# Will this change to a Trainium2 kernel pass its check?

The kernel runs 3 model parts in a row (gptneo, difft, gpt2xl) on the 8 cores of one Trainium2 chip. It is written with Tile and Bass and kept as a source tree under src/, which a build step joins into one file. The check builds it, runs it in the instruction-level simulator with the race detector on, and compares the outputs with a reference. The source before the change passes.

## The change

~~~diff
--- a/src/common/exchange.py
+++ b/src/common/exchange.py
@@ -1,7 +1,6 @@
 from contextlib import contextmanager
 from src.common.types import GROUPS
-RING = 8
-IN_FLIGHT = 2
+STEPS, SENDS = 8, 14
 class Exchange:
     def __init__(self, mesh, name, tiles):
         self.mesh, self.name, self.tiles, self.waited, self.arrived, self.got = mesh, name, tiles, False, {}, {}
@@ -14,7 +13,6 @@
         mesh.first = False
     def _send(self, piece, send, **pattern):
         mesh, tile = self.mesh, self.tiles[piece]
-        mesh.retire()
         arrived = mesh.ctx.tc.alloc_semaphore(f"got_{self.name}_{piece}", fresh=True)
         slot = mesh.slot()
         local = mesh.sent[slot]
@@ -25,7 +23,7 @@
         self.waited, self.arrived[piece] = True, (arrived, go.ins.remote_sem_inc())
         self.got[piece] = self.arrived[piece]
         mesh.counts[slot] += go.ins.local_sem_inc()
-        mesh.flying.append((mesh.phase, f"{self.name}_{piece}", slot, mesh.counts[slot], send))
+        mesh.flying.append((mesh.phase, f"{self.name}_{piece}", local, mesh.counts[slot], send))
     def scatter(self, piece, send):
         self._send(piece, send, rearrange="R p S f -> S p R f")
     def gather(self, piece, send):
@@ -36,18 +34,19 @@
             self.mesh.await_(engine, f"{self.name}_{piece}", sem, count, tile)
 class Mesh:
     def __init__(self, ctx):
-        self.ctx, self.first, self.count, self.phase, self.flying, self.owed = ctx, True, 0, 0, [], []
+        self.ctx, self.first, self.count, self.phase, self.flying = ctx, True, 0, 0, []
         self.signals, self.signalled = 0, ctx.tc.alloc_semaphore("signalled")
-        self.ring = [ctx.tc.alloc_semaphore(f"step_{i}") for i in range(RING)]
-        self.sent, self.counts, self.sends = [ctx.tc.alloc_semaphore(f"sent_{i}") for i in range(RING)], [0] * RING, 0
+        self.ring = [ctx.tc.alloc_semaphore(f"step_{i}") for i in range(STEPS)]
+        self.sent, self.counts, self.sends = [ctx.tc.alloc_semaphore(f"sent_{i}") for i in range(SENDS)], [0] * SENDS, 0
     def _step(self):
         self.count += 1
-        return self.ring[self.count % RING]
+        return self.ring[self.count % STEPS]
     def slot(self):
         self.sends += 1
-        while any(f[2] == self.sends % RING for f in self.flying):
-            self.retire(len(self.flying) - 1)
-        return self.sends % RING
+        slot = self.sends % SENDS
+        while any(f[2] is self.sent[slot] for f in self.flying):
+            self.retire(1)
+        return slot
     @contextmanager
     def section(self, name, tensors):
         step = self._step()
@@ -59,18 +58,17 @@
         with self.ctx.tc.tile_critical(name=f"wait_{name}", done={(step, 1): [tensor]}):
             engine.clobber_nop([engine.lower_ap(tensor)])
             engine.wait_ge(sem, count).then_inc(step, 1)
-    def retire(self, keep=IN_FLIGHT):
-        while self.flying and (len(self.flying) > keep or self.flying[0][0] < self.phase):
-            _, name, slot, count, send = self.flying.pop(0)
-            self.await_(self.ctx.nc.gpsimd, f"sent_{name}", self.sent[slot], count, send)
+    def retire(self, count):
+        for _, name, sem, total, send in self.flying[:count]:
+            self.await_(self.ctx.nc.gpsimd, f"sent_{name}", sem, total, send)
+        del self.flying[:count]
     def next_phase(self):
-        self.retire(len(self.flying))
+        self.retire(sum(f[0] < self.phase for f in self.flying))
         self.phase += 1
     def close(self):
-        self.retire(0)
+        self.retire(len(self.flying))
         with self.section("close", []):
-            for sem, count in (*self.owed, (self.signalled, self.signals)):
-                self.ctx.nc.gpsimd.wait_ge(sem, count)
+            self.ctx.nc.gpsimd.wait_ge(self.signalled, self.signals)
     def open(self, name, tiles):
         return Exchange(self, name.replace(".", "_"), tiles)
 
--- a/src/common/order.py
+++ b/src/common/order.py
@@ -21,4 +21,6 @@
         if next(stage, None) is None:
             return
         yield True
+def lazily(make):
+    yield from make()
 
--- a/src/common/rank0.py
+++ b/src/common/rank0.py
@@ -19,6 +19,6 @@
             rank, target, engines = route(arm)
             for recv, rows in blocks:
                 nc.gpsimd.remote_dma(recv[rank, :, :], rows, arrived, local, pid=target.pnc, routing_id=target.rid, dma_engine_mask=engines)
-    mesh.owed.append((local, ENGINES * len(blocks)))
+    mesh.flying += [(mesh.phase, f"{name}_{n}", local, ENGINES * len(blocks), rows) for n, (_, rows) in enumerate(blocks)]
     return arrived, CORES * ENGINES * len(blocks)
 
--- a/src/difft/config.py
+++ b/src/difft/config.py
@@ -9,7 +9,7 @@
     return OWN * len(CHUNKS[c])
 def first_slot(c):
     return OWN if c == "a" else 0
-_AT = {"a": dict(rd0="d.fa", h01="g.db", o1="d.fa", dn1="d.qb", mid1="d.fa", h0="g.ub", qkv="g.ub", att="g.db", o="g.db", mid="g.db", up="d.fa", dn="d.fa", fin="d.qb", out="x.a", out1="end"),
+_AT = {"a": dict(rd0="d.fa", h01="g.db", o1="d.fa", dn1="d.qb", mid1="d.fa", h0="g.ub", qkv="g.ub", att="g.db", o="g.db", mid="g.db", up="d.fa", dn="d.fa", fin="d.qb", out="d.qb", out1="d.ab"),
        "b": dict(rd0="d.ub", h01="d.qb", o1="x.a", dn1="x.f", mid1="d.ub", h0="d.fa", qkv="d.qb", att="d.qb", o="d.ab", mid="x.a", up="d.ub", dn="d.db", fin="x.f", out="end", out1="end")}
 def _per_chunk(name, size, first, last):
     return {f"d.{name}.{c}": (size(c), _AT[c].get(first, first), _AT[c].get(last, last)) for c in CHUNKS}
--- a/src/difft/qkv.py
+++ b/src/difft/qkv.py
@@ -30,15 +30,22 @@
         for j in range(len(CHUNKS[c])):
             out = rows[:, k0:k1, j * 128 : (j + 1) * 128].rearrange("p k (r i) -> p r k i", r=8)
             (nc.vector.tensor_copy if (j + p) % 2 else nc.scalar.copy)(out=out, in_=view[:, :, :, j * OWN : (j + 1) * OWN])
+    turned = []
+    def turn_last():
+        j, g, heads = turned.pop()
+        view = turn(ctx, [heads[:, h, :] for h in range(4)], 128, E)
+        evac(ctx, qT[:, :, j * 128 : (j + 1) * 128], view[:, 0:2, :], scale=SCALE)
+        evac(ctx, a["d.kT"][:, :, g * 128 : (g + 1) * 128], view[:, 2:4, :])
     for j, g in enumerate(CHUNKS[c]):
         def done(col, bank):
             if col:
                 evac(ctx, a["d.v"][:, g, :], bank)
-                return
-            turned = rotate(ctx, g, bank)
-            view = turn(ctx, [turned[:, h, :] for h in range(4)], 128, E)
-            evac(ctx, qT[:, :, j * 128 : (j + 1) * 128], view[:, 0:2, :], scale=SCALE)
-            evac(ctx, a["d.kT"][:, :, g * 128 : (g + 1) * 128], view[:, 2:4, :])
-        yield from tokens_still(ctx, lambda k: rows[:, k, j * 128 : (j + 1) * 128], 128, range(KD), [(0, 2 * VE, "mm"), (2 * VE, VE, "at")],
-                     lambda k, col: ctx.dw["qkv"](k)[:, col : col + (VE if col else 2 * VE)], done)
+            else:
+                turned.append((j, g, rotate(ctx, g, bank)))
+        for n, _ in enumerate(tokens_still(ctx, lambda k: rows[:, k, j * 128 : (j + 1) * 128], 128, range(KD), [(0, 2 * VE, "mm"), (2 * VE, VE, "at")],
+                                           lambda k, col: ctx.dw["qkv"](k)[:, col : col + (VE if col else 2 * VE)], done)):
+            if n == 0 and j:
+                turn_last()
+            yield True
+    turn_last()
 
--- a/src/gpt2xl/config.py
+++ b/src/gpt2xl/config.py
@@ -8,7 +8,7 @@
 SLOTS = KD * OWN
 BUFFERS = {
     "x.wqkv": (KD * 3 * QKV * 2, "d.qb", "x.a"),
-    "x.wo": (2 * D * 2, "d.qb", "x.a"),
+    "x.wo": (2 * D * 2, "d.ab", "x.a"),
     "x.wup": (KD * HID * 2, "d.ub", "x.f"),
     "x.wdn": (KF * D * 2, "d.ub", "x.f"),
     "x.cols": (91 * 4, "g.qa", "end"),
@@ -37,7 +37,7 @@
     "x.rd": (8 * SLOTS * 2, "d.db", "end"),
     "x.y": (SLOTS * 2, "end", "end"),
     "x.rows": (D * 2, "end", "end"),
-    "x.all": (8 * D * 2, "end", "end"),
+    "x.all": (8 * D * 2, "x.f", "end"),
 }
 EXCHANGES = {
     "x.h0": ("tokens", "x.hs", "x.h", KD, OWN, 1),
--- a/src/gpt2xl/ffn.py
+++ b/src/gpt2xl/ffn.py
@@ -18,16 +18,18 @@
 def down(ctx):
     w, hid, rows = ctx.xw["dn"], ctx.arena["x.hid"], dict(blocks(HID))
     yield from partial(ctx, "x.d", range(KF), lambda k, d, n: w(k)[:, d * 128 : d * 128 + n], lambda k: hid[0 : rows[k], k, :])
+def open_rows(ctx):
+    every = ctx.arena.new("x.all", [OWN, 8, D], BF16)
+    ctx.ex["x.all"] = ctx.mesh.open("x.all", [every])
 def finish(ctx):
     a, nc, n = ctx.arena, ctx.nc, OWN
-    y, rows, every = a.new("x.y", [128, KD, n], BF16), a.new("x.rows", [n, D], BF16), a.new("x.all", [n, 8, D], BF16)
-    exchange = ctx.mesh.open("x.all", [every])
+    y, rows, every = a.new("x.y", [128, KD, n], BF16), a.new("x.rows", [n, D], BF16), a["x.all"]
     yield from ctx.ex["x.d"].sums(y)
     nc.vector.tensor_add(out=y[:], in0=y[:], in1=a["x.x1"][:])
     for d0, d1 in ((0, 8), (8, 12)):
         evac(ctx, rows[:, d0 * 128 : d1 * 128].rearrange("p (b r) -> p b r", r=128), turn(ctx, [y[:, d, :] for d in range(d0, d1)], 128, n))
     evac(ctx, rows[:, 1536:D], turn(ctx, [y[0:64, 12, :]], 64, n)[:, 0, :])
-    exchange.gather(0, rows[:])
-    exchange.wait(nc.sync, 0)
+    ctx.ex["x.all"].gather(0, rows[:])
+    ctx.ex["x.all"].wait(nc.sync, 0)
     nc.sync.dma_start(out=ctx.outs[2].rearrange("(r j) d -> j r d", j=n), in_=every[:, 0:OWNERS, :])
 
--- a/src/gpt2xl/load.py
+++ b/src/gpt2xl/load.py
@@ -10,8 +10,6 @@
     ctx.xw = w
     w["qkv"] = Panels(ctx, "x.wqkv", D, 3 * QKV, 7, BF16)
     w["qkv"].load(ctx.stream, [(slice(j * QKV, (j + 1) * QKV), ins[f"gpt2xl_w_{n}"][:, ctx.mine(192, QKV)]) for j, n in enumerate(("q", "k", "v"))])
-    w["o"] = Panels(ctx, "x.wo", QKV, D, 2, BF16)
-    w["o"].load(ctx.stream, [(slice(0, D), ins["gpt2xl_w_o"][ctx.mine(192, QKV), :])])
 def weights2(ctx):
     w = ctx.xw
     w["up"] = Panels(ctx, "x.wup", D, HID, 7, BF16)
@@ -42,8 +40,12 @@
     for n, raw in enumerate(ctx.x_raw):
         for pair in range(2):
             bank = turn(ctx, [raw[:, j, 2 * pair : 2 * pair + 2, :].rearrange("p h e -> p (h e)") for j in range(STAGE)], 128, 128)
-            evac(ctx, kT[:, pair, n * STAGE : (n + 1) * STAGE, 0:PAST], bank, on="act")
+            evac(ctx, kT[:, pair, n * STAGE : (n + 1) * STAGE, 0:PAST], bank, on="dve" if pair else "act")
         yield True
+def weights_o(ctx):
+    w, ins = ctx.xw, ctx.ins
+    w["o"] = Panels(ctx, "x.wo", QKV, D, 2, BF16)
+    w["o"].load(ctx.stream, [(slice(0, D), ins["gpt2xl_w_o"][ctx.mine(192, QKV), :])])
 def values(ctx):
     ctx.xv = []
     for b in range(0, B, STAGE):
--- a/src/gptneo/config.py
+++ b/src/gptneo/config.py
@@ -7,8 +7,8 @@
     return 128 * len(CHUNKS[c])
 def slots(c):
     return OWN * len(CHUNKS[c])
-_AT = {"a": dict(mid1="g.ob", sum="g.fa", o1="g.ob", dn1="g.ub", qkv="g.qa", att="g.qb", o="g.qb", mid="g.qb", up="g.fa", dn="g.fa", fin="g.ub", out="x.a", out1="end"),
-       "b": dict(mid1="g.fa", sum="g.db", o1="g.fa", dn1="d.fa", qkv="g.qb", att="g.ob", o="g.ob", mid="g.fa", up="g.ub", dn="g.db", fin="d.fa", out="x.a", out1="end")}
+_AT = {"a": dict(mid1="g.ob", sum="g.fa", o1="g.ob", dn1="g.ub", qkv="g.qa", att="g.qb", o="g.qb", mid="g.qb", up="g.fa", dn="g.fa", fin="g.ub", out="g.ub", out1="g.db"),
+       "b": dict(mid1="g.fa", sum="g.db", o1="g.fa", dn1="d.fa", qkv="g.qb", att="g.ob", o="g.ob", mid="g.fa", up="g.ub", dn="g.db", fin="d.fa", out="d.qb", out1="d.ab")}
 def _per_chunk(name, size, first, last):
     return {f"g.{name}.{c}": (size(c), _AT[c].get(first, first), _AT[c].get(last, last)) for c in CHUNKS}
 BUFFERS = {
--- a/src/schedule.py
+++ b/src/schedule.py
@@ -1,5 +1,5 @@
 from src.common import consts, output
-from src.common.order import chain, part, run, weave
+from src.common.order import chain, lazily, part, run, weave
 from src.common.output import Output, token_tiles
 from src.common.shared import open_exchange
 from src.difft import attn as d_attn, config as d_config, ffn as d_ffn, finish as d_finish, load as d_load, oproj as d_oproj, qkv as d_qkv
@@ -10,9 +10,12 @@
     consts.make(c)
     g_load.columns(c)
     g_qkv.layer_norm(c)
-    run(g_load.weights1(c))
+    weights = g_load.weights1(c)
+    run(part(weights, 4))
     g_load.more_columns(c)
     d_load.small(c)
+    c.stream.gate(c.ex["g.h0.a"].exchange.got[1])
+    run(weights)
     x_load.small(c)
     c.stream.gate(c.ex["g.h0.b"].exchange.got[1])
     run(g_load.weights2(c), g_load.weights_up(c))
@@ -36,44 +39,50 @@
     d_load.weights1(c)
     weave(chain(g_ffn.up(c, "a"), g_ffn.down(c, "a")), (g_oproj.middle(c, "b"), 9, 2.5), (g_finish.sums(c, "a"), 27, 4))
 def g_ub(c):
-    weave(g_ffn.up(c, "b"), (g_finish.finish(c, "a"), 4, 1), (d_qkv.qkv(c, "a"), 11, 1.2))
+    y = Output(c, 0, "g.nat.a", g_config.slots("a"), g_config.D)
+    weave(g_ffn.up(c, "b"), (chain(g_finish.finish(c, "a"), y.turn(c.arena["g.y.a"], y.width)), 4, 1), (d_qkv.qkv(c, "a"), 11, 1.2))
     c.stream.gate(c.ex["d.h0.a"].exchange.got[1])
     d_load.weights2(c)
+    sent = output.send(c, "y0a", [y])
+    c.stores = [("y0a", [y], sent, [token_tiles(c, 0, g_config.CHUNKS["a"], g_config.OWN)])]
 def g_db(c):
     x_load.raw_keys(c)
     weave(g_ffn.down(c, "b"), (chain(d_attn.attention(c, "a"), d_oproj.project(c, "a")), 1, 0.9), (d_oproj.middle(c, "a"), 13, 1), (g_finish.sums(c, "b"), 12, 3))
+    output.store(c, *c.stores.pop())
 def d_fa(c):
     weave(chain(d_ffn.up(c, "a"), d_ffn.down(c, "a")), (g_finish.finish(c, "b"), 1, 2))
 def d_qb(c):
     c.stream.gate(c.ex["d.h0.b"].exchange.got[1])
     x_load.weights1(c)
     main = chain(d_qkv.qkv(c, "b"), x_load.keys(c), x_qkv.qkv(c))
-    weave(main, (chain(d_finish.finish(c, "a"), x_qkv.first_norm(c)), 6, 1), (d_attn.attention(c, "b"), 5, 2))
+    y0, y1 = Output(c, 0, "g.nat.b", g_config.slots("b"), g_config.D), Output(c, 1, "d.nat.a", d_config.slots("a"), d_config.D)
+    first = chain(d_finish.finish(c, "a"), x_qkv.first_norm(c), y0.turn(c.arena["g.y.b"], y0.width), lazily(lambda: y1.turn(c.arena["d.y.a"], y1.width)))
+    weave(main, (first, 6, 1), (d_attn.attention(c, "b"), 5, 2))
+    sent = output.send(c, "y0b", [y0, y1])
+    c.stores.append(("y0b", [y0, y1], sent, [token_tiles(c, 0, g_config.CHUNKS["b"], g_config.OWN), token_tiles(c, 1, d_config.CHUNKS["a"], d_config.OWN)]))
 def d_ab(c):
+    x_load.weights_o(c)
     x_load.values(c)
     run(d_oproj.project(c, "b"))
 def x_a(c):
-    c.out = [Output(c, 0, f"g.nat.{k}", g_config.slots(k), g_config.D) for k in "ab"] + [Output(c, 1, "d.nat.a", d_config.slots("a"), d_config.D)]
-    turns = [o.turn(c.arena[y], o.width) for o, y in zip(c.out, ("g.y.a", "g.y.b", "d.y.a"))]
-    weave(chain(x_attn.attention(c), x_oproj.project(c)), (d_oproj.middle(c, "b"), 4, 2), (chain(*turns), 1, 1))
+    output.store(c, *c.stores.pop())
+    weave(chain(x_attn.attention(c), x_oproj.project(c)), (d_oproj.middle(c, "b"), 4, 2))
 def d_ub(c):
-    c.out_sent = output.send(c, "first", c.out)
     c.stream.gate(c.ex["d.h1.b"].exchange.got[1])
     x_load.weights2(c)
     x_load.weights3(c)
     weave(d_ffn.up(c, "b"), (x_oproj.middle(c), 3, 2))
 def d_db(c):
-    tiles = [token_tiles(c, 0, g_config.CHUNKS[k], g_config.OWN) for k in "ab"] + [token_tiles(c, 1, d_config.CHUNKS["a"], d_config.OWN)]
-    output.store(c, "first", c.out, c.out_sent, tiles)
     run(d_ffn.down(c, "b"))
 def x_f(c):
+    x_ffn.open_rows(c)
     weave(chain(x_ffn.up(c), x_ffn.down(c)), (d_finish.finish(c, "b"), 8, 4))
 def end(c):
     y1 = Output(c, 1, "d.nat.b", d_config.slots("b"), d_config.D)
     run(y1.turn(c.arena["d.y.b"], y1.width))
-    sent = output.send(c, "last", [y1])
+    sent = output.send(c, "y1b", [y1])
     run(x_ffn.finish(c))
-    output.store(c, "last", [y1], sent, [token_tiles(c, 1, d_config.CHUNKS["b"], d_config.OWN)])
+    output.store(c, "y1b", [y1], sent, [token_tiles(c, 1, d_config.CHUNKS["b"], d_config.OWN)])
 PHASES = [
     ("load", ("g.h0.a", "g.h0.b"), lambda c: start(c)),
     ("g.qa", (), lambda c: g_qa(c)),
~~~

## Review

No result has been printed yet. The change rewrites the send ring in src/common/exchange.py, moves buffers between phases and reorders output sends. As before the change, next_phase retires just sends of an earlier phase, so a send of the present phase may outlive it; what goes is the retire() at the start of each _send, which left at most IN_FLIGHT sends unretired before the new one was added. What do the phases run in src/schedule.py?

~~~text
$ cat -n src/schedule.py | sed -n '1,80p'
1	from src.common import consts, output
2	from src.common.order import chain, part, run, weave
3	from src.common.output import Output, token_tiles
4	from src.common.shared import open_exchange
5	from src.difft import attn as d_attn, config as d_config, ffn as d_ffn, finish as d_finish, load as d_load, oproj as d_oproj, qkv as d_qkv
6	from src.gpt2xl import attn as x_attn, config as x_config, ffn as x_ffn, load as x_load, oproj as x_oproj, qkv as x_qkv
7	from src.gptneo import attn as g_attn, config as g_config, ffn as g_ffn, finish as g_finish, load as g_load, oproj as g_oproj, qkv as g_qkv
8	def start(c):
9	    g_load.rows(c)
10	    consts.make(c)
11	    g_load.columns(c)
12	    g_qkv.layer_norm(c)
13	    run(g_load.weights1(c))
14	    g_load.more_columns(c)
15	    d_load.small(c)
16	    x_load.small(c)
17	    c.stream.gate(c.ex["g.h0.b"].exchange.got[1])
18	    run(g_load.weights2(c), g_load.weights_up(c))
19	def prepare(c):
20	    c.g.turn()
21	    yield True
22	    yield from g_load.residual(c)
23	    yield True
24	    d_load.work(c)
25	    yield True
26	    c.x.turn()
27	def g_qa(c):
28	    weave(g_qkv.qkv(c, "a"), (prepare(c), 4, 1))
29	def g_qb(c):
30	    weave(g_qkv.qkv(c, "b"), (chain(g_attn.attention(c, "a"), g_oproj.project(c, "a")), 1, 0.8))
31	def g_ob(c):
32	    run(g_load.weights_down(c))
33	    weave(g_attn.attention(c, "b"), (g_oproj.middle(c, "a"), 1, 1.3))
34	    run(g_oproj.project(c, "b"))
35	def g_fa(c):
36	    d_load.weights1(c)
37	    weave(chain(g_ffn.up(c, "a"), g_ffn.down(c, "a")), (g_oproj.middle(c, "b"), 9, 2.5), (g_finish.sums(c, "a"), 27, 4))
38	def g_ub(c):
39	    weave(g_ffn.up(c, "b"), (g_finish.finish(c, "a"), 4, 1), (d_qkv.qkv(c, "a"), 11, 1.2))
40	    c.stream.gate(c.ex["d.h0.a"].exchange.got[1])
41	    d_load.weights2(c)
42	def g_db(c):
43	    x_load.raw_keys(c)
44	    weave(g_ffn.down(c, "b"), (chain(d_attn.attention(c, "a"), d_oproj.project(c, "a")), 1, 0.9), (d_oproj.middle(c, "a"), 13, 1), (g_finish.sums(c, "b"), 12, 3))
45	def d_fa(c):
46	    weave(chain(d_ffn.up(c, "a"), d_ffn.down(c, "a")), (g_finish.finish(c, "b"), 1, 2))
47	def d_qb(c):
48	    c.stream.gate(c.ex["d.h0.b"].exchange.got[1])
49	    x_load.weights1(c)
50	    main = chain(d_qkv.qkv(c, "b"), x_load.keys(c), x_qkv.qkv(c))
51	    weave(main, (chain(d_finish.finish(c, "a"), x_qkv.first_norm(c)), 6, 1), (d_attn.attention(c, "b"), 5, 2))
52	def d_ab(c):
53	    x_load.values(c)
54	    run(d_oproj.project(c, "b"))
55	def x_a(c):
56	    c.out = [Output(c, 0, f"g.nat.{k}", g_config.slots(k), g_config.D) for k in "ab"] + [Output(c, 1, "d.nat.a", d_config.slots("a"), d_config.D)]
57	    turns = [o.turn(c.arena[y], o.width) for o, y in zip(c.out, ("g.y.a", "g.y.b", "d.y.a"))]
58	    weave(chain(x_attn.attention(c), x_oproj.project(c)), (d_oproj.middle(c, "b"), 4, 2), (chain(*turns), 1, 1))
59	def d_ub(c):
60	    c.out_sent = output.send(c, "first", c.out)
61	    c.stream.gate(c.ex["d.h1.b"].exchange.got[1])
62	    x_load.weights2(c)
63	    x_load.weights3(c)
64	    weave(d_ffn.up(c, "b"), (x_oproj.middle(c), 3, 2))
65	def d_db(c):
66	    tiles = [token_tiles(c, 0, g_config.CHUNKS[k], g_config.OWN) for k in "ab"] + [token_tiles(c, 1, d_config.CHUNKS["a"], d_config.OWN)]
67	    output.store(c, "first", c.out, c.out_sent, tiles)
68	    run(d_ffn.down(c, "b"))
69	def x_f(c):
70	    weave(chain(x_ffn.up(c), x_ffn.down(c)), (d_finish.finish(c, "b"), 8, 4))
71	def end(c):
72	    y1 = Output(c, 1, "d.nat.b", d_config.slots("b"), d_config.D)
73	    run(y1.turn(c.arena["d.y.b"], y1.width))
74	    sent = output.send(c, "last", [y1])
75	    run(x_ffn.finish(c))
76	    output.store(c, "last", [y1], sent, [token_tiles(c, 1, d_config.CHUNKS["b"], d_config.OWN)])
77	PHASES = [
78	    ("load", ("g.h0.a", "g.h0.b"), lambda c: start(c)),
79	    ("g.qa", (), lambda c: g_qa(c)),
80	    ("g.qb", ("g.o.a", "g.h1.a"), lambda c: g_qb(c)),
~~~

The change moves buffers between phases, and the spans of the difft buffers are wanted. Which first and last phases do the send buffers of difft have?

~~~text
$ cat -n src/difft/config.py | sed -n '1,70p'
1	T, D, HID, E, VE = 512, 1536, 512, 96, 192
2	KD, KF = D // 128, HID // 128
3	EPS, SCALE, OUT_SCALE, LAM0 = 1e-5, 0.102062073, 0.4, 0.6
4	CHUNKS = {"a": (0,), "b": (1, 2, 3)}
5	OWN = 16
6	def tokens(c):
7	    return 128 * len(CHUNKS[c])
8	def slots(c):
9	    return OWN * len(CHUNKS[c])
10	def first_slot(c):
11	    return OWN if c == "a" else 0
12	_AT = {"a": dict(rd0="d.fa", h01="g.db", o1="d.fa", dn1="d.qb", mid1="d.fa", h0="g.ub", qkv="g.ub", att="g.db", o="g.db", mid="g.db", up="d.fa", dn="d.fa", fin="d.qb", out="x.a", out1="end"),
13	       "b": dict(rd0="d.ub", h01="d.qb", o1="x.a", dn1="x.f", mid1="d.ub", h0="d.fa", qkv="d.qb", att="d.qb", o="d.ab", mid="x.a", up="d.ub", dn="d.db", fin="x.f", out="end", out1="end")}
14	def _per_chunk(name, size, first, last):
15	    return {f"d.{name}.{c}": (size(c), _AT[c].get(first, first), _AT[c].get(last, last)) for c in CHUNKS}
16	BUFFERS = {
17	    "d.wqkv": (KD * 576 * 2, "g.fa", "d.qb"),
18	    "d.wo": (2 * D * 2, "g.fa", "d.ab"),
19	    "d.wgu": (KD * 2 * HID * 2, "g.ub", "d.ub"),
20	    "d.wdn": (KF * D * 2, "g.ub", "d.db"),
21	    "d.cols": (24 * 4, "g.qa", "x.a"),
22	    "d.cols.rows": (256, "load", "g.qa"),
23	    "d.raw": (768 + 384, "load", "g.qa"),
24	    "d.trig": (4 * 2 * 48 * 2, "load", "d.qb"),
25	    "d.gh": (VE * 4, "g.qa", "d.ab"),
26	    "d.cut": (4, "g.qa", "d.ab"),
27	    "d.kT": (2 * T * 2, "g.ub", "d.ab"),
28	    "d.v": (4 * VE * 2, "g.ub", "d.ab"),
29	    **_per_chunk("h0s", lambda c: KD * slots(c) * 2, "h0", "h01"),
30	    **_per_chunk("h0", lambda c: KD * tokens(c) * 2, "h0", "qkv"),
31	    **_per_chunk("h0n", lambda c: KD * tokens(c) * 2, "qkv", "qkv"),
32	    **_per_chunk("qT", lambda c: 2 * tokens(c) * 2, "qkv", "att"),
33	    **_per_chunk("mixT", lambda c: 2 * tokens(c) * 2, "att", "o"),
34	    **_per_chunk("so", lambda c: KD * tokens(c) * 2, "o", "o1"),
35	    **_per_chunk("ro", lambda c: KD * tokens(c) * 2, "o", "mid"),
36	    **_per_chunk("yo", lambda c: KD * slots(c) * 2, "mid", "mid"),
37	    **_per_chunk("x1", lambda c: KD * slots(c) * 4, "mid", "fin"),
38	    **_per_chunk("hs", lambda c: KD * slots(c) * 2, "mid", "mid1"),
39	    **_per_chunk("hag", lambda c: KD * tokens(c) * 2, "mid", "up"),
40	    **_per_chunk("hid", lambda c: KF * tokens(c) * 2, "up", "dn"),
41	    **_per_chunk("sd", lambda c: KD * tokens(c) * 2, "rd0", "dn1"),
42	    **_per_chunk("rd", lambda c: KD * tokens(c) * 2, "rd0", "fin"),
43	    **_per_chunk("y", lambda c: KD * slots(c) * 2, "fin", "end"),
44	    **_per_chunk("nat", lambda c: D * 2, "out", "out1"),
45	}
46	EXCHANGES = {}
47	for _c in CHUNKS:
48	    EXCHANGES[f"d.h0.{_c}"] = ("tokens", f"d.h0s.{_c}", f"d.h0.{_c}", KD, slots(_c), 2)
49	    EXCHANGES[f"d.o.{_c}"] = ("sums", f"d.so.{_c}", f"d.ro.{_c}", KD, slots(_c), 2)
50	    EXCHANGES[f"d.h1.{_c}"] = ("tokens", f"d.hs.{_c}", f"d.hag.{_c}", KD, slots(_c), 2)
51	    EXCHANGES[f"d.d.{_c}"] = ("sums", f"d.sd.{_c}", f"d.rd.{_c}", KD, slots(_c), 2)
52	_ALL = ("core_a", "core_b", "hbm")
53	SHARDS = {
54	    **{f"difft_w_{n}": (None, _ALL) for n in ("q", "k", "v", "mgate", "mup")},
55	    "difft_w_o": (_ALL, None),
56	    "difft_w_mdown": (_ALL, None),
57	}
~~~

The change holds the tile of rotate until the next chunk. Which pool and tag does rotate use in src/difft/qkv.py?

~~~text
$ cat -n src/difft/qkv.py | sed -n '1,50p'
1	from src.common.evac import evac
2	from src.common.matmul import tokens_still
3	from src.common.transpose import turn
4	from src.common.types import ALU, BF16, F32
5	from src.difft.config import CHUNKS, E, KD, OWN, SCALE, T, VE, tokens
6	def rotate(ctx, g, bank):
7	    nc, trig = ctx.nc, ctx.arena["d.trig"]
8	    view = bank.rearrange("p (h two a) -> p h two a", h=4, two=2)
9	    cos = trig[:, 0, g, :].unsqueeze(1).unsqueeze(1).broadcast_to([128, 4, 2, 48])
10	    sin = trig[:, 1, g, :].unsqueeze(1).broadcast_to([128, 4, 48])
11	    by_cos = ctx.sums.tile([128, 4, 2, 48], F32, name="by_cos", tag="centred")
12	    by_sin = ctx.sums.tile([128, 4, 2, 48], F32, name="by_sin", tag="scaled")
13	    out = ctx.work.tile([128, 4, 2, 48], BF16, name="turned", tag="turned")
14	    nc.vector.tensor_tensor(out=by_cos[:], in0=view, in1=cos, op=ALU.mult)
15	    nc.vector.tensor_tensor(out=by_sin[:, :, 0, :], in0=view[:, :, 1, :], in1=sin, op=ALU.mult)
16	    nc.vector.tensor_tensor(out=by_sin[:, :, 1, :], in0=view[:, :, 0, :], in1=sin, op=ALU.mult)
17	    nc.vector.tensor_tensor(out=out[:, :, 0, :], in0=by_cos[:, :, 0, :], in1=by_sin[:, :, 0, :], op=ALU.subtract)
18	    nc.vector.tensor_tensor(out=out[:, :, 1, :], in0=by_cos[:, :, 1, :], in1=by_sin[:, :, 1, :], op=ALU.add)
19	    return out[:].rearrange("p h two a -> p h (two a)")
20	def qkv(ctx, c):
21	    a, nc = ctx.arena, ctx.nc
22	    if c == "a":
23	        a.new("d.kT", [E, 2, T], BF16)
24	        a.new("d.v", [128, 4, VE], BF16)
25	    qT = a.new(f"d.qT.{c}", [E, 2, tokens(c)], BF16)
26	    rows = a.new(f"d.h0n.{c}", [128, KD, tokens(c)], BF16)
27	    h0 = ctx.ex[f"d.h0.{c}"]
28	    for p in range(h0.pieces):
29	        (k0, k1), view = h0.span(p), h0.received(p)
30	        for j in range(len(CHUNKS[c])):
31	            out = rows[:, k0:k1, j * 128 : (j + 1) * 128].rearrange("p k (r i) -> p r k i", r=8)
32	            (nc.vector.tensor_copy if (j + p) % 2 else nc.scalar.copy)(out=out, in_=view[:, :, :, j * OWN : (j + 1) * OWN])
33	    for j, g in enumerate(CHUNKS[c]):
34	        def done(col, bank):
35	            if col:
36	                evac(ctx, a["d.v"][:, g, :], bank)
37	                return
38	            turned = rotate(ctx, g, bank)
39	            view = turn(ctx, [turned[:, h, :] for h in range(4)], 128, E)
40	            evac(ctx, qT[:, :, j * 128 : (j + 1) * 128], view[:, 0:2, :], scale=SCALE)
41	            evac(ctx, a["d.kT"][:, :, g * 128 : (g + 1) * 128], view[:, 2:4, :])
42	        yield from tokens_still(ctx, lambda k: rows[:, k, j * 128 : (j + 1) * 128], 128, range(KD), [(0, 2 * VE, "mm"), (2 * VE, VE, "at")],
43	                     lambda k, col: ctx.dw["qkv"](k)[:, col : col + (VE if col else 2 * VE)], done)
~~~

The rotate tile is held longer in difft qkv, so the point at which tokens_still yields and calls done decides its life. Where does src/ define tokens_still, turn, evac, weave, chain and part?

~~~text
$ grep -rnE 'def (tokens_still|turn|evac|weave|chain|part|run|gate|load|rotate|more_columns|small)\b|tokens_still\(' src
src/gptneo/load.py:26:def more_columns(ctx):
src/common/transpose.py:1:def turn(ctx, blocks, rows, cols):
src/common/output.py:10:    def turn(self, y, count):
src/common/stream.py:7:    def gate(self, arrival):
src/common/stream.py:9:    def load(self, tile, pieces, queues=None):
src/common/stream.py:29:    def load(self, stream, sources):
src/common/order.py:1:def run(*stages):
src/common/order.py:5:def weave(main, *sides):
src/common/order.py:16:def chain(*stages):
src/common/order.py:19:def part(stage, units):
src/common/evac.py:2:def evac(ctx, out, in_, scale=None, bias=None, on=None):
src/common/vectors.py:20:    def turn(self):
src/common/matmul.py:20:def tokens_still(ctx, tokens, rows, ks, cols, weight, done):
src/difft/load.py:19:def small(ctx):
src/difft/qkv.py:6:def rotate(ctx, g, bank):
src/difft/qkv.py:42:        yield from tokens_still(ctx, lambda k: rows[:, k, j * 128 : (j + 1) * 128], 128, range(KD), [(0, 2 * VE, "mm"), (2 * VE, VE, "at")],
src/build.py:158:def load(name):
src/gpt2xl/load.py:23:def small(ctx):
~~~

In src/difft/qkv.py rotate takes its result from the work pool, tag turned, and the change moves the turn that fills qT and kT behind a later yield. How do weave, chain and part in src/common/order.py count units before a side starts?

~~~text
$ cat -n src/common/order.py | sed -n '1,30p'
1	def run(*stages):
2	    for stage in stages:
3	        for _ in stage:
4	            pass
5	def weave(main, *sides):
6	    due = [float(start) for _, start, _ in sides]
7	    open_ = [True] * len(sides)
8	    for unit, _ in enumerate(main, 1):
9	        for n, (stage, _, every) in enumerate(sides):
10	            while open_[n] and unit >= due[n]:
11	                open_[n] = next(stage, None) is not None
12	                due[n] += every
13	    for n, (stage, _, _) in enumerate(sides):
14	        if open_[n]:
15	            run(stage)
16	def chain(*stages):
17	    for stage in stages:
18	        yield from stage
19	def part(stage, units):
20	    for _ in range(units):
21	        if next(stage, None) is None:
22	            return
23	        yield True
~~~

The point at which a chunk of d.qkv is turned depends on the yields of tokens_still. How often does tokens_still in src/common/matmul.py yield, and is done called before or after its last yield?

~~~text
$ cat -n src/common/matmul.py | sed -n '1,50p'
1	UNIT = 8
2	def weights_still(ctx, outs, ks, weight, moving, n, done, kind="mm", lead=0, pieces=1, unit=UNIT):
3	    count, ks = 0, list(ks)
4	    cut = len(ks) // pieces
5	    groups = [outs[:lead]] * bool(lead) + [[o] for o in outs[lead:]]
6	    for group in groups:
7	        banks = [ctx.mm(kind) for _ in group]
8	        for piece in range(pieces if len(group) > 1 else 1):
9	            part = ks[piece * cut : (piece + 1) * cut] if len(group) > 1 else ks
10	            for (m, rows), bank in zip(group, banks):
11	                for k in part:
12	                    ctx.nc.tensor.matmul(bank[0:rows, 0:n], lhsT=weight(k, m), rhs=moving(k), start=k == ks[0], stop=k == ks[-1])
13	                    count += 1
14	                    if k != ks[-1] and count % unit == 0:
15	                        yield True
16	                if part[-1] == ks[-1]:
17	                    done(m, bank[0:rows, 0:n])
18	                    if count % unit == 0:
19	                        yield True
20	def tokens_still(ctx, tokens, rows, ks, cols, weight, done):
21	    banks = {c: ctx.mm(kind) for c, _, kind in cols}
22	    for i, k in enumerate(ks):
23	        for c, width, _ in cols:
24	            ctx.nc.tensor.matmul(banks[c][0:rows, 0:width], lhsT=tokens(k), rhs=weight(k, c), start=i == 0, stop=i == len(ks) - 1)
25	        if i % 4 == 3 and i < len(ks) - 1:
26	            yield True
27	    for c, width, _ in cols:
28	        done(c, banks[c][0:rows, 0:width])
29	    yield True
~~~

The d.qb phase starts d_attn.attention of chunk b as a side of d_qkv.qkv. What does src/difft/attn.py read of qT, kT and v, and in which order does it yield?

~~~text
$ cat -n src/difft/attn.py | sed -n '1,80p'
1	from src.common.evac import evac
2	from src.common.norm import rsqrt_of
3	from src.common.softmax import add_mask, exp_rows, pipeline
4	from src.common.transpose import turn
5	from src.common.types import ACTF, ALU, BF16
6	from src.difft.config import CHUNKS, E, EPS, OUT_SCALE, VE, tokens
7	def attention(ctx, c):
8	    nc, a = ctx.nc, ctx.arena
9	    kT, v, qT = a["d.kT"], a["d.v"], a[f"d.qT.{c}"]
10	    mixT = a.new(f"d.mixT.{c}", [E, 2, tokens(c)], BF16)
11	    probs, turned, mixed = {}, {}, {}
12	    def scores(u):
13	        n, g = u
14	        keys, maps = g + 1, []
15	        for m in range(2):
16	            s = ctx.mm("at")
17	            nc.tensor.matmul(s[:, 0 : keys * 128], lhsT=qT[:, m, n * 128 : (n + 1) * 128], rhs=kT[:, m, 0 : keys * 128], start=True, stop=False)
18	            add_mask(ctx, s[:, g * 128 : keys * 128], a["c.causal"], True)
19	            maps.append(exp_rows(ctx, s[:, 0 : keys * 128]))
20	        (e0, inv0), (e1, inv1) = maps
21	        nc.vector.tensor_scalar(out=e1, in0=e1, scalar1=inv1, scalar2=a["d.cut"][:], op0=ALU.mult, op1=ALU.mult)
22	        nc.vector.scalar_tensor_tensor(out=e0, in0=e0, scalar=inv0, in1=e1, op0=ALU.mult, op1=ALU.subtract)
23	        probs[u] = e0
24	    def turn_probs(u):
25	        keys = u[1] + 1
26	        turned[u] = ctx.work.tile([128, 4, 128], BF16, name="pT", tag="pT")
27	        evac(ctx, turned[u][:, 0:keys, :], turn(ctx, [probs[u][:, j * 128 : (j + 1) * 128] for j in range(keys)], 128, 128))
28	    def mix(u):
29	        keys, m = u[1] + 1, ctx.mm()[:, 0:VE]
30	        for j in range(keys):
31	            nc.tensor.matmul(m, lhsT=turned[u][:, j, :], rhs=v[:, j, :], start=j == 0, stop=j == keys - 1)
32	        sq, total = ctx.work.tile([128, VE], BF16, name="mix_sq", tag="mix_sq", bufs=1), ctx.tiny("mix_ss")
33	        nc.scalar.activation(out=sq[:], in_=m, func=ACTF.Square, accum_out=total[:])
34	        r = rsqrt_of(ctx, total[:], VE, EPS)
35	        nc.vector.tensor_scalar_mul(out=r, in0=r, scalar1=OUT_SCALE)
36	        mixed[u] = ctx.work.tile([128, 2, E], BF16, name="mixn", tag="mixn")
37	        nc.vector.scalar_tensor_tensor(out=mixed[u][:].rearrange("p h e -> p (h e)"), in0=m, scalar=r, in1=a["d.gh"][:], op0=ALU.mult, op1=ALU.mult)
38	    def turn_mix(u):
39	        evac(ctx, mixT[:, :, u[0] * 128 : (u[0] + 1) * 128], turn(ctx, [mixed[u][:, h, :] for h in range(2)], 128, E))
40	    yield from pipeline(list(enumerate(CHUNKS[c])), (scores, 0), (turn_probs, 2), (mix, 3), (turn_mix, 5))
~~~

tokens_still yields after i of 3 and 7 and once after done, thus three units a chunk with KD of 12; chunk 2 turns after unit 9 in the change, where the side's steps fall at units 5, 7 and 9. How does pipeline in src/common/softmax.py step and yield?

~~~text
$ grep -rnE . src/common/softmax.py
1:from src.common.rsqrt import use_ln_exp
2:from src.common.types import ACTF, ALU, AXIS, BF16
3:def exp_rows(ctx, scores, name="exps", width=512):
4:    nc, (rows, n) = ctx.nc, scores.shape
5:    top, total = ctx.tiny("row_max"), ctx.tiny("row_sum")
6:    nc.vector.tensor_reduce(out=top[0:rows, :], in_=scores, axis=AXIS.X, op=ALU.max, negate=True)
7:    use_ln_exp(ctx)
8:    e = ctx.work.tile([128, width], BF16, name=name, tag=name, bufs=4)
9:    nc.scalar.activation(out=e[0:rows, 0:n], in_=scores, func=ACTF.Exp, bias=top[0:rows, :], scale=1.0, accum_out=total[0:rows, :])
10:    inv = ctx.tiny("row_inv")
11:    nc.vector.reciprocal(out=inv[0:rows, :], in_=total[0:rows, :])
12:    return e[0:rows, 0:n], inv[0:rows, :]
13:def add_mask(ctx, scores, mask, stop):
14:    ctx.nc.tensor.matmul(scores, lhsT=ctx.arena["c.ident"][:], rhs=mask[:], start=False, stop=stop)
15:def pipeline(units, *phases):
16:    last = max(lag for _, lag in phases)
17:    for t in range(len(units) + last):
18:        for phase, lag in reversed(phases):
19:            if 0 <= t - lag < len(units):
20:                phase(units[t - lag])
21:        yield True
~~~

pipeline yields once a step, so at unit 9 step 2 runs scores of (2, 3), which reads qT columns 256 to 384 and kT columns 0 to 512 before turn_last for chunk 2. Which lines of lib/concourse speak of bytes that now belong to another tensor or of shadow memory?

~~~text
$ grep -rnE 'another tensor|other tensor'"'"'s|another tile'"'"'s|use.after.free|shadow mem|written since|poison|invalidat.*alloc|mark_uninit|NaN.?fill|fill.*nan' lib/concourse
(library or docs, not printed)
~~~

Line 462 of lib/concourse/bass_interp_rust.pyi showed that reads of unwritten bytes, or of bytes of another tensor, raise by default. The change also adds a gate on g.h0.a inside start. Which engine does gate in src/common/stream.py block?

~~~text
$ cat -n src/common/stream.py | sed -n '1,40p'
1	from src.common.types import size_of
2	RING = 16
3	class Stream:
4	    def __init__(self, ctx):
5	        self.ctx, self.sems, self.next = ctx, [ctx.tc.alloc_semaphore(f"stream_{i}") for i in range(RING)], 0
6	        self.behind = None
7	    def gate(self, arrival):
8	        self.behind = arrival
9	    def load(self, tile, pieces, queues=None):
10	        tc, sem = self.ctx.tc, self.sems[self.next % RING]
11	        self.next += 1
12	        with tc.tile_critical(name=f"load_{self.next}", done={(sem, 16 * len(pieces)): [tile[:]]}):
13	            if self.behind:
14	                self.ctx.nc.sync.wait_ge(*self.behind)
15	                self.behind = None
16	            for n, (out, in_) in enumerate(pieces):
17	                (queues[n % len(queues)] if queues else self.ctx.nc.sync).dma_start(out=out, in_=in_).then_inc(sem, 16)
18	class Panels:
19	    def __init__(self, ctx, name, rows, cols, per, dtype, part=128):
20	        self.per, self.rows, self.part, self.cols = per, rows, part, cols
21	        blocks = -(-rows // part)
22	        at, self.tiles = 0, []
23	        for first in range(0, blocks, per):
24	            n = min(per, blocks - first)
25	            self.tiles.append(ctx.arena.piece(name, at, [part, n, cols], dtype))
26	            at += n * cols * size_of(dtype)
27	    def __call__(self, k):
28	        return self.tiles[k // self.per][0 : min(self.part, self.rows - k * self.part), k % self.per, :]
29	    def load(self, stream, sources):
30	        for _ in self.loads(stream, sources):
31	            pass
32	    def loads(self, stream, sources):
33	        p = self.part
34	        for t, tile in enumerate(self.tiles):
35	            r0, pieces = t * self.per * p, []
36	            full = min(self.per, (self.rows - r0) // p)
37	            rest = min(self.rows, r0 + self.per * p) - r0 - full * p
38	            for cols, src in sources:
39	                if full:
40	                    pieces.append((tile[:, 0:full, cols], src[r0 : r0 + full * p, :].rearrange("(k p) e -> p k e", p=p)))
~~~

gate makes the next load wait on sync, so the point at which g.h0.a piece 1 is sent decides whether the gate can block. What does layer_norm in src/gptneo/qkv.py send, and on which order of chunks?

~~~text
$ cat -n src/gptneo/qkv.py | sed -n '1,35p'
1	from src.common.evac import evac
2	from src.common.matmul import weights_still
3	from src.common.norm import spread
4	from src.common.rsqrt import rsqrt
5	from src.common.transpose import turn
6	from src.common.types import ALU, BF16, F32
7	from src.gptneo.config import CHUNKS, D, E, EPS, HEADS, KD, OWN, SCALE, T, slots, tokens
8	def layer_norm(ctx):
9	    nc, a = ctx.nc, ctx.arena
10	    x, xn = a["g.own"], a.new("g.xn", [80, D], BF16)
11	    stats, mv = (t[0:80, :] for t in (ctx.tiny("bn", 24), ctx.tiny("mv", 2)))
12	    for j in range(4):
13	        nc.vector.bn_stats(out=stats[:, 6 * j : 6 * j + 6], in_=x[:, 512 * j : 512 * j + 512])
14	    nc.vector.bn_aggr(out=mv, in_=stats.rearrange("p (j s) -> p j s", j=4))
15	    nc.vector.tensor_scalar(out=xn[:], in0=x[:], scalar1=mv[:, 0:1], scalar2=rsqrt(ctx, mv[:, 1:2], EPS), op0=ALU.subtract, op1=ALU.mult)
16	    ctx.g1.turn()
17	    banks = [turn(ctx, [xn[:, (k + j) * 128 : (k + j + 1) * 128] for j in range(8)], 80, 128) for k in range(0, KD, 8)]
18	    for c in CHUNKS:
19	        n, s0 = slots(c), CHUNKS[c][0] * OWN
20	        for piece, bank in enumerate(banks):
21	            k, part = 8 * piece, ctx.sums.tile([128, 8, n], F32, name="ln_part", tag="centred")
22	            nc.vector.tensor_tensor(out=part[:], in0=bank[:, :, s0 : s0 + n], in1=spread(ctx.g1("g_a")[:, k : k + 8], n), op=ALU.mult)
23	            nc.vector.tensor_tensor(out=ctx.ex[f"g.h0.{c}"].own(piece)[:], in0=part[:], in1=spread(ctx.g1("b_a")[:, k : k + 8], n), op=ALU.add)
24	            ctx.ex[f"g.h0.{c}"].send(piece)
25	def qkv(ctx, c):
26	    a, n, g = ctx.arena, tokens(c), len(CHUNKS[c])
27	    t0 = CHUNKS[c][0] * 128
28	    if c == "a":
29	        a.new("g.kT", [128, HEADS, T], BF16)
30	        a.new("g.v", [128, 5, HEADS * E], BF16)
31	    qT = a.new(f"g.qT.{c}", [128, HEADS, n], BF16)
32	    def done(m, bank):
33	        what, h = m
34	        view = bank.rearrange("p (r g i) -> p r g i", r=8, g=g)
35	        if what == "v":
~~~

The lines showed the next load waiting on sync for g.h0.a piece 1, which layer_norm sends before the new gate, so no cycle was found there. Line 462 of bass_interp_rust.pyi says that reads of unwritten or foreign bytes raise by default. Open remains the packed arena size, along with the DMA queue depth. Does the changed kernel fail at the early read of qT and kT?

## Verdict

1. Exchange: next_phase retires sends of earlier phases, as before; _send no longer retires down to IN_FLIGHT. slot retires a send before its semaphore is reused. Queue depth was not read: open.
2. Memory: g.nat.a adds bytes in g.ub. The packed size was not computed: open.
3. Gate on g.h0.a: layer_norm sends piece 1 (src/gptneo/qkv.py line 24) first; no cycle found.
4. Main hazard: difft qkv. tokens_still with KD 12 yields after i=3, after i=7 and after done, so chunk b's three chunks end at units 3, 6 and 9. Before, done turned chunk 2 into qT and kT ahead of unit 9. Now turn_last for chunk 2 runs after the yield of unit 9.
5. weave starts attention b at unit 5, every 2: pipeline steps 0, 1, 2 at units 5, 7, 9. Step 2 emits scores((2, 3)), reading qT columns 256:384 and kT columns 0:512 (src/difft/attn.py line 17).
6. Chunks 0 and 1 are turned before units 4 and 7, in time. qT 256:384 and kT 384:512 are not written when step 2 is emitted; a later write cannot order the read. By default the simulator raises on reads of such bytes.

Forecast: bad read.

## The check

~~~text
tile_stack_gptneo_difft_gpt2xl.py: 39 modules, 1419 lines
E   concourse.bass_interp.WorkerFailure: Worker process crashed during simulation: 1 (exit code 1), 2 (exit code 1), 3 (exit code 1), 4 (exit code 1), 5 (exit code 1), 6 (exit code 1), 8 (exit code 1)
E   Worker 1 raised RuntimeError: Attempt to read data for sbuf tensor d_qT_b_3843 (id: 250) accessed memory that's potentially conflicting with
E     - d_h0n_a_1857 (debug: Some(OpDebugInfo(OpDebugInfoData { op_name: None, tensorizer_id: None, filename: Some("tile_stack_gptneo_difft_gpt2xl.py"), lineno: Some(51), bass_funcname: Some("common_arena__Arena.new"), kernel_name: Some("test_tile_stack_gptneo_difft_gpt2xl:timed_kernel"), 
E    [len(self.mem_ids) = 381]
E   caused by RuntimeError: in instruction I-11317: OpDebugInfo(OpDebugInfoData { op_name: None, tensorizer_id: None, filename: Some("tile_stack_gptneo_difft_gpt2xl.py"), lineno: Some(564), bass_funcname: Some("difft_attn__attention.<locals>.scores"), kernel_name: Some("test_tile_stack_gptneo_difft_gpt2xl:timed_kernel"), 
E   (The other workers' errors are in this exception's `raised`, and on stderr.)
1 failed
~~~

## Finding the cause

The run raised on d_qT_b in scores of src/difft/attn.py, on bytes of d_h0n_a, as traced. One candidate is a start of 6 for attention b, which puts its steps at units 6, 8 and 10 and so moves it against the later main units. Which lines of src/ draw PSUM banks of each kind?

~~~text
$ grep -rnE '\.mm\(|\.tp\(|kind=|"at"|"st"|weights_still\(|psum\[' src
src/gptneo/attn.py:15:        s = ctx.mm("at")
src/gptneo/attn.py:31:            mixes[h] = ctx.mm()
src/gptneo/ffn.py:11:    yield from weights_still(ctx, [(f, 128) for f in range(KF)], range(KD), lambda k, f: ctx.gw["up"](k)[:, f * 128 : (f + 1) * 128], ctx.ex[f"g.h1.{c}"], n, done, lead=3, pieces=2)
src/gptneo/ffn.py:18:    yield from weights_still(ctx, [(d, 128) for d in range(KD)], range(KF), lambda k, d: ctx.gw["dn"](k)[:, d * 128 : (d + 1) * 128], lambda k: hid[:, k, :], n, done)
src/gptneo/qkv.py:45:    yield from weights_still(ctx, outs, range(KD), lambda k, m: ctx.gw[m[0]](k)[:, m[1] * E : (m[1] + 1) * E], ctx.ex[f"g.h0.{c}"], n, done, lead=2, pieces=2)
src/gptneo/oproj.py:12:    yield from weights_still(ctx, [(d, 128) for d in range(KD)], range(HEADS), lambda h, d: ctx.gw["o"](h)[:, d * 128 : (d + 1) * 128], lambda h: mixT[:, h, :], n, done)
src/common/transpose.py:3:    view = ctx.tp()[0:cols, 0 : len(blocks) * rows].rearrange("p (b r) -> p b r", r=rows)
src/common/norm.py:10:    bank = ctx.mm("st")[:, 0:n]
src/common/norm.py:56:    bank = ctx.mm("st")[:, 0:n]
src/common/ctx.py:22:            "at": stack.enter_context(tc.psum_pool(name="ps_at", bufs=2)),
src/common/ctx.py:23:            "st": stack.enter_context(tc.psum_pool(name="ps_st", bufs=1)),
src/common/ctx.py:25:    def mm(self, kind="mm"):
src/common/ctx.py:26:        return self.psum[kind].tile([128, 512], F32, name=f"bank_{kind}", tag=kind)
src/common/ctx.py:28:        return self.psum["tp"].tile([128, 1024], BF16, name="bank_tp", tag="tp")
src/common/vectors.py:22:        bank = ctx.tp()
src/common/matmul.py:2:def weights_still(ctx, outs, ks, weight, moving, n, done, kind="mm", lead=0, pieces=1, unit=UNIT):
src/common/matmul.py:7:        banks = [ctx.mm(kind) for _ in group]
src/common/matmul.py:21:    banks = {c: ctx.mm(kind) for c, _, kind in cols}
src/difft/attn.py:16:            s = ctx.mm("at")
src/difft/attn.py:29:        keys, m = u[1] + 1, ctx.mm()[:, 0:VE]
src/difft/ffn.py:18:    yield from weights_still(ctx, order, range(KD), lambda k, m: ctx.dw["gu"](k)[:, m[1] * HID + m[0] * 128 : m[1] * HID + (m[0] + 1) * 128], ctx.ex[f"d.h1.{c}"], n, done, lead=3, pieces=2)
src/difft/ffn.py:25:    yield from weights_still(ctx, [(d, 128) for d in range(KD)], range(KF), lambda k, d: ctx.dw["dn"](k)[:, d * 128 : (d + 1) * 128], lambda k: hid[:, k, :], n, done)
src/difft/qkv.py:45:        for n, _ in enumerate(tokens_still(ctx, lambda k: rows[:, k, j * 128 : (j + 1) * 128], 128, range(KD), [(0, 2 * VE, "mm"), (2 * VE, VE, "at")],
src/difft/oproj.py:12:    yield from weights_still(ctx, [(d, 128) for d in range(KD)], range(2), lambda h, d: ctx.dw["o"](h)[:, d * 128 : (d + 1) * 128], lambda h: mixT[:, h, :], n, done)
src/gpt2xl/attn.py:12:        scores = ctx.mm("at")[0 : 2 * B, 0:KEYS]
src/gpt2xl/attn.py:27:        bank = ctx.mm("st")
src/gpt2xl/attn.py:33:        mix = ctx.mm()[:, 0 : 2 * B]
src/gpt2xl/ffn.py:17:    yield from weights_still(ctx, outs, range(KD), lambda k, f: w(k)[:, f * 128 : f * 128 + width[f]], sequences(ctx.ex["x.h1"]), B, done)
src/gpt2xl/qkv.py:41:    yield from weights_still(ctx, [((what, pair), 128) for what in "qkv" for pair in range(2)], range(KD), weight, sequences(ctx.ex["x.h0"]), B, done, unit=24)
src/gpt2xl/oproj.py:12:        bank = ctx.mm()
~~~

The main generator of d.qb goes on with x_load.keys and x_qkv.qkv after unit 9. Where does x_qkv yield while it holds banks, so that a step of attention could wait on it?

~~~text
$ cat -n src/gpt2xl/qkv.py | sed -n '1,70p'
1	from src.common.matmul import weights_still
2	from src.common.norm import blocks, mean_f32, mean_of, norm, spread
3	from src.common.types import ALU, BF16, F32
4	from src.gpt2xl.config import B, D, EPS, GROUP, KD, OWN, OWNERS, PAST, QKV, SCALE, ZPITCH
5	def first_norm(ctx):
6	    a, nc, n = ctx.arena, ctx.nc, OWN
7	    x3, h = a.new("x.x3", [128, KD, n], BF16), ctx.ex["x.h0"]
8	    nc.gpsimd.memset(x3[:, KD - 1, :], 0.0)
9	    nc.gpsimd.memset(h.own(0)[:, KD - 1, :], 0.0)
10	    odd = a["d.y.a"][:].rearrange("p k (j two) -> p k j two", two=2)[:, :, :, 1]
11	    nc.vector.tensor_copy(out=x3[:, 0:12, :], in_=odd)
12	    nc.vector.tensor_copy(out=x3[0:64, 12, :], in_=odd[0:64, 0, :])
13	    yield from norm(ctx, h, x3, D, n, EPS, ctx.x("g_a"), ctx.x("b_a"), mean_of(ctx, x3, D, n))
14	    yield True
15	    x3b = a.new("x.x3b", [128, KD, n], F32)
16	    nc.vector.tensor_tensor(out=x3b[:], in0=x3[:], in1=spread(ctx.x("b_o"), n), op=ALU.add)
17	    mean_f32(ctx, a.new("x.mean", [128, n], F32)[:], x3b[:], D, n)
18	def sequences(gathered):
19	    rows = dict(blocks(D))
20	    return lambda k: gathered(k)[0 : rows[k], 0:OWNERS, :]
21	def qkv(ctx):
22	    a, nc = ctx.arena, ctx.nc
23	    qT, vT = a.new("x.qT", [128, 2, B], F32), a.new("x.vT", [128, 2, B], F32)
24	    kT, qz = a["x.kT"], a.new("x.qz", [128, 2, 3, ZPITCH], BF16)
25	    nc.vector.memset(qz[:], 0.0)
26	    def done(m, bank):
27	        what, pair = m
28	        bias = ctx.x(f"b_{what}", pair)
29	        if what == "q":
30	            nc.vector.tensor_scalar(out=qT[:, pair, :], in0=bank, scalar1=bias, scalar2=SCALE, op0=ALU.add, op1=ALU.mult)
31	            for half in range(2):
32	                spots = qz[64 * half : 64 * half + 64, pair, :, :].rearrange("p g (i w) -> p g i w", w=34)[:, :, :, half]
33	                nc.vector.tensor_copy(out=spots, in_=qT[64 * half : 64 * half + 64, pair, :].rearrange("p (g i) -> p g i", i=GROUP))
34	        elif what == "k":
35	            nc.vector.tensor_scalar(out=kT[:, pair, :, PAST], in0=bank, scalar1=bias, scalar2=None, op0=ALU.add)
36	        else:
37	            nc.vector.tensor_scalar(out=vT[:, pair, :], in0=bank, scalar1=bias, scalar2=None, op0=ALU.add)
38	    def weight(k, m):
39	        col = "qkv".index(m[0]) * QKV + m[1] * 128
40	        return ctx.xw["qkv"](k)[:, col : col + 128]
41	    yield from weights_still(ctx, [((what, pair), 128) for what in "qkv" for pair in range(2)], range(KD), weight, sequences(ctx.ex["x.h0"]), B, done, unit=24)
~~~

The units of x_load.keys follow unit 9 directly, and the first of them must come after turn_last for a step at unit 10 to be safe. How often does keys in src/gpt2xl/load.py yield?

~~~text
$ cat -n src/gpt2xl/load.py | sed -n '1,62p'
1	import numpy as np
2	from src.common.evac import evac
3	from src.common.stream import Panels
4	from src.common.transpose import turn
5	from src.common.types import BF16, F32
6	from src.common.vectors import Columns
7	from src.gpt2xl.config import B, D, HID, PAST, PITCH, QKV, STAGE, ZPITCH
8	def weights1(ctx):
9	    ins, w = ctx.ins, {}
10	    ctx.xw = w
11	    w["qkv"] = Panels(ctx, "x.wqkv", D, 3 * QKV, 7, BF16)
12	    w["qkv"].load(ctx.stream, [(slice(j * QKV, (j + 1) * QKV), ins[f"gpt2xl_w_{n}"][:, ctx.mine(192, QKV)]) for j, n in enumerate(("q", "k", "v"))])
13	def weights2(ctx):
14	    w = ctx.xw
15	    w["up"] = Panels(ctx, "x.wup", D, HID, 7, BF16)
16	    w["up"].load(ctx.stream, [(slice(0, HID), ctx.ins["gpt2xl_w_up"])])
17	def weights3(ctx):
18	    w = ctx.xw
19	    w["dn"] = Panels(ctx, "x.wdn", HID, D, 4, BF16)
20	    w["dn"].load(ctx.stream, [(slice(0, D), ctx.ins["gpt2xl_w_down"])])
21	def small(ctx):
22	    ins = ctx.ins
23	    own = [(n, ins[f"gpt2xl_{n}"][ctx.mine(192, QKV)]) for n in ("b_q", "b_k", "b_v")]
24	    ctx.x = Columns(ctx, "x.cols", own + [(n, ins[f"gpt2xl_{n}"]) for n in ("g_a", "b_a", "b_o", "g_m", "b_m", "b_down", "b_up")], ctx.nc.sync)
25	    counts = np.ones((8, 128, 1), np.float32)
26	    counts[0:7, 64:128] = 0.0
27	    table = ctx.nc.inline_tensor(counts, name="head_counts")
28	    mask = ctx.arena.new("x.mask", [128, 1], F32)
29	    ctx.nc.sync.dma_start(out=mask[:], in_=table[ctx.mine(1, 1), :, :].rearrange("r p o -> p (r o)"))
30	def _past(ctx, tile, name, b):
31	    src = ctx.ins[name][b : b + STAGE, ctx.mine(3, 4), :, :]
32	    ctx.stream.load(tile, [(tile[:, :, h, :], src[:, h, :, :].rearrange("b s e -> s b e")) for h in range(4)])
33	def raw_keys(ctx):
34	    ctx.x_raw = []
35	    for b in range(0, B, STAGE):
36	        ctx.x_raw.append(ctx.arena.piece("x.raw", b * 512, [128, STAGE, 4, 64], BF16))
37	        _past(ctx, ctx.x_raw[-1], "gpt2xl_k_past", b)
38	def keys(ctx):
39	    kT = ctx.arena.new("x.kT", [128, 2, B, PITCH], BF16)
40	    for n, raw in enumerate(ctx.x_raw):
41	        for pair in range(2):
42	            bank = turn(ctx, [raw[:, j, 2 * pair : 2 * pair + 2, :].rearrange("p h e -> p (h e)") for j in range(STAGE)], 128, 128)
43	            evac(ctx, kT[:, pair, n * STAGE : (n + 1) * STAGE, 0:PAST], bank, on="dve" if pair else "act")
44	        yield True
45	def weights_o(ctx):
46	    w, ins = ctx.xw, ctx.ins
47	    w["o"] = Panels(ctx, "x.wo", QKV, D, 2, BF16)
48	    w["o"].load(ctx.stream, [(slice(0, D), ins["gpt2xl_w_o"][ctx.mine(192, QKV), :])])
49	def values(ctx):
50	    ctx.xv = []
51	    for b in range(0, B, STAGE):
52	        ctx.xv.append(ctx.arena.piece("x.v", b * 512, [128, STAGE, 4, 64], BF16))
53	        _past(ctx, ctx.xv[-1], "gpt2xl_v_past", b)
~~~

src/gpt2xl/load.py lines 38 to 44 showed that keys yields once a stage with tp banks alone, so unit 10 resumes qkv and runs turn_last first; qkv.py line 41 holds one mm bank per group. Does the run pass once attention b starts at unit 6, with its steps at 6, 8 and 10?

The message names d_qT_b, read in scores of src/difft/attn.py, on bytes last written through d_h0n_a. In d_qb, weave starts attention b at unit 5 with a step every 2 units, so step 2, scores of (2, 3), is emitted after unit 9. tokens_still yields three times a chunk, and the changed qkv in src/difft/qkv.py passes on the third yield of the last chunk, which is unit 9, before its final turn_last. qT columns 256 to 384 and kT columns 384 to 512 are thus written after the matmul that reads them. Moving the turn behind that yield, with the start of 5 kept in src/schedule.py, set it off. A start of 6 puts the steps at 6, 8 and 10, after the turns before units 4, 7 and 10.

~~~diff
--- a/src/schedule.py
+++ b/src/schedule.py
@@ -57,7 +57,7 @@
     main = chain(d_qkv.qkv(c, "b"), x_load.keys(c), x_qkv.qkv(c))
     y0, y1 = Output(c, 0, "g.nat.b", g_config.slots("b"), g_config.D), Output(c, 1, "d.nat.a", d_config.slots("a"), d_config.D)
     first = chain(d_finish.finish(c, "a"), x_qkv.first_norm(c), y0.turn(c.arena["g.y.b"], y0.width), lazily(lambda: y1.turn(c.arena["d.y.a"], y1.width)))
-    weave(main, (first, 6, 1), (d_attn.attention(c, "b"), 5, 2))
+    weave(main, (first, 6, 1), (d_attn.attention(c, "b"), 6, 2))
     sent = output.send(c, "y0b", [y0, y1])
     c.stores.append(("y0b", [y0, y1], sent, [token_tiles(c, 0, g_config.CHUNKS["b"], g_config.OWN), token_tiles(c, 1, d_config.CHUNKS["a"], d_config.OWN)]))
 def d_ab(c):
~~~

The kernel likely passes: each score step of chunk b comes after the turn that fills its part of qT and kT, and the deferral of the turns stays whole. The open risk is a later fault that the early stop hid, such as the longer flight of the sends or the output stores.

~~~text
tile_stack_gptneo_difft_gpt2xl.py: 39 modules, 1419 lines
Relative error of output 0 in the simulator: 4.757e-03
Relative error of output 1 in the simulator: 6.747e-03
Relative error of output 2 in the simulator: 8.115e-03
1 passed
~~~

## Why

In the changed src/difft/qkv.py, the last chunk's turn_last follows the yield of unit 9; before the change, done turned that chunk ahead of that yield. In src/schedule.py, weave still started attention of chunk b at unit 5 with a step every 2 units, so at unit 9 scores of (2, 3) was emitted before the writes of qT columns 256 to 384 and kT columns 384 to 512. The failing run raised in scores on d_qT_b; its printed lines name neither the step nor kT, so the step is inferred from the source and the share of kT is not isolated. With the start moved to 6 and nothing else altered, the kernel passed. Here the kernel failed with the third score step emitted before the last chunk's turn, and passed with it emitted after.

Read before the verdict: src/schedule.py:1-80, src/difft/config.py:1-70, src/difft/qkv.py:1-50, src/common/order.py:1-30, src/common/matmul.py:1-50, src/difft/attn.py:1-80, src/common/stream.py:1-40, src/gptneo/qkv.py:1-35.
